# Will this change to a Trainium2 kernel pass its check?

The kernel runs 4 model parts in a row (eva02, gmlpl, whispd, pythia410) on the 8 cores of one Trainium2 chip. It is written with Tile and Bass and kept as a source tree under src/, which a build step joins into one file. The check builds it, runs it in the instruction-level simulator with the race detector on, and compares the outputs with a reference. The source before the change passes.

## The change

~~~diff
--- a/src/gmlpl/steps.py
+++ b/src/gmlpl/steps.py
@@ -10,6 +10,7 @@
     with Section(env, f"gmlp_in_{wave}") as s:
         prime(env, s, k, Act.Gelu_apprx_tanh)
         v = project.GateHalf(env, s, p, k, w)
+        warm(env, s, k, 2)
         used = []
         def ahead():
             v.biases()
@@ -36,7 +37,7 @@
         ps_done, mv = shared_stats.collect(env, s, k, w.st_all, w.mv, w.n, 6, c.EPS)
         s.keep(ps_done, pairs[3])
         done = between(s)
-        warm(env, s, k, 2)
+        warm(env, s, k, 4)
         wait(env.nc.tensor, done)
         env.fill.put(s, 3, (7, 3, 2))
         warm(env, s, k, 1)
@@ -53,7 +54,9 @@
             s.keep(t, w.part)
 def finish(env, k, p, wave, x, pair):
     with Section(env, f"gmlp_out_{wave}") as s:
-        output.own_rows(env, s, p, k, p.w[wave], x, pair)()
+        rest = output.own_rows(env, s, p, k, p.w[wave], x, pair)
+        warm(env, s, k, 5)
+        rest()
 def store(env, w):
     rows = slice(w.tokens.start, w.tokens.stop)
     env.nc.sync.dma_start(out=env.outs[1][rows, :].rearrange("(i p) d -> i p d", p=128), in_=env.y1[w.tiles[0]:w.tiles[-1] + 1])
--- a/src/whispd/cross_attention.py
+++ b/src/whispd/cross_attention.py
@@ -3,6 +3,7 @@
 from src.common.arena import BF16
 from src.common.env import AX
 from src.common.section import wait
+from src.common.warm import warm
 from src.whispd import config as c
 def attend(env, s, p, k, queries):
     nc, a = env.nc, env.arena
@@ -16,6 +17,7 @@
             mm = nc.tensor.matmul(a.pair(h, 384, c.T)[:, i, :], lhsT=p.q[g][r:r + 64, :], rhs=p.ckt[g][r:r + 64, i * 384:(i + 1) * 384], start=True, stop=True)
         scored.append(s.pe(mm))
     env.fill.put(s, 1, hold=True)
+    warm(env, s, k, 2)
     for h in range(c.HEADS):
         ps = a.pair(h, 384, c.T)
         wait(nc.vector, scored[h])
--- a/src/whispd/steps.py
+++ b/src/whispd/steps.py
@@ -17,6 +17,7 @@
         t = row_norm(env, s, [p.ln[0]], [(p.xb[:], p.xn[:], None)], c.EPS)
         s.keep(t, p.xb, p.xn)
         env.fill.put(s, len(env.fill.left), (7, 5))
+        warm(env, s, k, 4)
 def self_attend(env, k, p):
     with Section(env, "whisp_self") as s:
         ready = turn(env, s, p, k, p.xn, p.ht, (4, 6), "g_a", "b_a", None)
@@ -32,6 +33,7 @@
         seed_rows(env, s, Halves(env.arena, 0, c.T, 384), [(k.ones[:, :c.T], p.brow[0]), (k.ident[:c.T, :c.T], p.xb)])
         warm(env, s, k, 3)
         s.keep(self_attention.turn_mix(env, s, p, k, 5), p.mixt)
+        warm(env, s, k, 2)
         s.keep(s.now("pe"), p.brow[0], p.xb, k.ones, env.arena.pairs[0])
         beside(s)
 def cross_attend(env, k, p):
@@ -43,11 +45,13 @@
         t = norm_sum(env, s, p.ln[1], ps, ticks, p.hi, p.xn)
         env.fill.put(s, 2, (7, 5))
         ready = turn(env, s, p, k, p.xn, p.ht, (4, 6), "g_c", "b_c", t)
+        warm(env, s, k, 1)
         low = low_part(env, s, ps, p.hi, p.lo)
         s.keep(ready, p.xn)
         prime(env, s, k, Act.Exp)
         qs, = heads_t(env, s, p, p.ht, ready, (p.q, p.wcq, (2, 3), "b_cq", 0.125, None))
         s.keep(s.now("pe"), p.wcq, p.ht)
+        warm(env, s, k, 1)
         cross_attention.attend(env, s, p, k, [qs, low, ready])
 def join(env, k, p, other):
     a = env.arena
@@ -88,6 +92,7 @@
 def finish(env, k, p):
     with Section(env, "whisp_out") as s:
         ps = Halves(env.arena, 0, c.OWN, 384)
+        warm(env, s, k, 4)
         ticks = add_rows(env, s, k, ps, p.land, 1, c.OWN)
         s.keep(ticks[-1], p.land, k.picks[c.OWN][0])
         copy_halves(env, s, ps, ticks, p.y2own)
~~~

## Review

The change adds calls of warm in src/gmlpl/steps.py, src/whispd/steps.py and src/whispd/cross_attention.py, the last with a new import from src.common.warm. Which bank does warm write, what does it read, and which semaphore or tick does it touch?

~~~text
$ cat -n src/common/warm.py | sed -n '1,70p'
1	from src.common.section import wait
2	BANK = 7
3	def warm(env, s, k, n):
4	    if not n:
5	        return None
6	    from_ident = k.ident[:].unsqueeze(1).to_broadcast([128, 4, 128])
7	    wait(env.nc.tensor, s.used.get(BANK))
8	    for _ in range(n):
9	        mm = env.nc.tensor.matmul(env.arena.bank(BANK), lhsT=k.ident[:], rhs=from_ident, start=True, stop=True)
10	    t = s.pe(mm)
11	    s.keep(t, k.ident, *env.arena.homes([BANK]))
12	    return t
13	def prime(env, s, k, func):
14	    wait(env.nc.scalar, s.primed)
15	    s.primed = s.act(env.nc.scalar.activation(out=k.prime[:], in_=k.ones[:, :1], func=func))
16	    s.keep(s.primed, k.prime, k.ones)
17	class Fill:
18	    def __init__(self, env):
19	        self.env, self.first, self.left, self.held = env, [], [], []
20	    def add(self, work, needs=False):
21	        self.left.append((work, needs))
22	    def urge(self, work):
23	        self.first.append((work, False))
24	    def put(self, s, n=1, banks=(BANK,), hold=False):
25	        found = bool(self.first or self.left)
26	        for i in range(min(n, len(self.first) + len(self.left))):
27	            bank = banks[i % len(banks)]
28	            work, needs = (self.first or self.left).pop(0)
29	            self.settle(s, None if needs else bank)
30	            wait(self.env.nc.tensor, *(s.used.values() if needs else [s.used.get(bank)]))
31	            body = work(s, bank)
32	            next(body)
33	            self.held.append((bank, body))
34	            if not hold:
35	                self.settle(s, bank)
36	        return found
37	    def settle(self, s, bank=None):
38	        for held in [h for h in self.held if bank in (None, h[0])]:
39	            self.held.remove(held)
40	            try:
41	                next(held[1])
42	            except StopIteration as stop:
43	                s.used[held[0]] = stop.value
44	                s.keep(stop.value, *self.env.arena.homes([held[0]]))
~~~

What stands around the first four of the five insertion points in src/whispd/steps.py, and which pairs or banks are live there?

~~~text
$ cat -n src/whispd/steps.py | sed -n '1,80p'
1	from concourse.mybir import ActivationFunctionType as Act
2	from src.common.norm import row_norm
3	from src.common.own import Halves, add_rows, copy_halves, seed_rows
4	from src.common.section import Section, wait
5	from src.common.warm import prime, warm
6	from src.whispd import config as c
7	from src.whispd import cross_attention, enter, ffn, self_attention
8	from src.whispd.block import back, heads_t, low_part, norm_sum, turn
9	TO_OWNERS = "R (S a) n -> S (R a) n"
10	TO_ALL = "R a n -> S (R a) n"
11	def enter_rows(env, k, p, bias, pair, idle=0):
12	    with Section(env, "whisp_enter") as s:
13	        warm(env, s, k, idle)
14	        enter.own_rows(env, s, p, k, bias, pair)
15	def self_norm(env, k, p):
16	    with Section(env, "whisp_norm") as s:
17	        t = row_norm(env, s, [p.ln[0]], [(p.xb[:], p.xn[:], None)], c.EPS)
18	        s.keep(t, p.xb, p.xn)
19	        env.fill.put(s, len(env.fill.left), (7, 5))
20	def self_attend(env, k, p):
21	    with Section(env, "whisp_self") as s:
22	        ready = turn(env, s, p, k, p.xn, p.ht, (4, 6), "g_a", "b_a", None)
23	        warm(env, s, k, 1)
24	        s.keep(ready, p.xn)
25	        prime(env, s, k, Act.Exp)
26	        keys, queries = self_attention.project(env, s, p, k, ready)
27	        wait(env.nc.tensor, ready)
28	        self_attention.masks(env, s, p, k, (0, 1))
29	        self_attention.attend(env, s, p, k, keys, queries)
30	def cross_enter(env, k, p, beside):
31	    with Section(env, "whisp_cross_in") as s:
32	        seed_rows(env, s, Halves(env.arena, 0, c.T, 384), [(k.ones[:, :c.T], p.brow[0]), (k.ident[:c.T, :c.T], p.xb)])
33	        warm(env, s, k, 3)
34	        s.keep(self_attention.turn_mix(env, s, p, k, 5), p.mixt)
35	        s.keep(s.now("pe"), p.brow[0], p.xb, k.ones, env.arena.pairs[0])
36	        beside(s)
37	def cross_attend(env, k, p):
38	    a = env.arena
39	    with Section(env, "whisp_cross") as s:
40	        ps = Halves(a, 0, c.T, 384)
41	        ticks = back(env, s, ps, p.mixt, p.wo, None)
42	        s.keep(ticks[-1], p.mixt, p.wo)
43	        t = norm_sum(env, s, p.ln[1], ps, ticks, p.hi, p.xn)
44	        env.fill.put(s, 2, (7, 5))
45	        ready = turn(env, s, p, k, p.xn, p.ht, (4, 6), "g_c", "b_c", t)
46	        low = low_part(env, s, ps, p.hi, p.lo)
47	        s.keep(ready, p.xn)
48	        prime(env, s, k, Act.Exp)
49	        qs, = heads_t(env, s, p, p.ht, ready, (p.q, p.wcq, (2, 3), "b_cq", 0.125, None))
50	        s.keep(s.now("pe"), p.wcq, p.ht)
51	        cross_attention.attend(env, s, p, k, [qs, low, ready])
52	def join(env, k, p, other):
53	    a = env.arena
54	    with Section(env, "whisp_join") as s:
55	        prime(env, s, k, Act.Exp)
56	        env.fill.put(s, 2, (7, 6))
57	        ps = Halves(a, 0, c.OWN, 384)
58	        mine = k.own[c.OWN][:]
59	        seed_rows(env, s, ps, [(k.ones[:, :c.OWN], p.brow[1]), (mine, p.hi), (mine, p.lo)])
60	        def beside():
61	            prime(env, s, k, Act.Gelu_apprx_tanh)
62	            env.fill.put(s, 1)
63	        u = cross_attention.weigh(env, s, p, 4, cross_attention.join(env, s, p, k, beside))
64	        ticks = back(env, s, ps, p.cmixt, p.wco, u)
65	        s.keep(ticks[-1], p.cmixt, p.wco, p.brow[1], p.hi, p.lo, k.own[c.OWN], k.ones)
66	        t = norm_sum(env, s, p.ln[2], ps, ticks, p.oh, p.xn2)
67	        env.fill.put(s, len(env.fill.left), (6, 7))
68	        low = low_part(env, s, ps, p.oh, p.ol)
69	        other.out(s, 5, other.stats(s))
70	        s.keep(t, p.xn2)
71	        s.keep(low, a.pairs[0])
72	def feed_forward(env, k, p, beside):
73	    with Section(env, "whisp_ffn") as s:
74	        ready = turn(env, s, p, k, p.xn, p.ht, (4, 6), "g_m", "b_m", None)
75	        beside(s)
76	        warm(env, s, k, 3)
77	        s.keep(s.now("pe"), p.xn)
78	        prime(env, s, k, Act.Gelu_apprx_tanh)
79	        hid = ffn.up(env, s, p, (0, 1, 2), ready)
80	        warm(env, s, k, 2)
~~~

Lines 3-12 of warm.py show warm writing bank 7 after s.used.get(7) and leaving s.used unchanged; put with hold=True leaves its second half unissued. Hazards: held bank 7 overwritten in cross_attention, bank 7 inside a live pair, and changed PE counts. What does attend do with bank 7 after the hold?

~~~text
$ cat -n src/whispd/cross_attention.py | sed -n '1,75p'
1	from concourse.mybir import AluOpType as Alu
2	from concourse.mybir import ActivationFunctionType as Act
3	from src.common.arena import BF16
4	from src.common.env import AX
5	from src.common.section import wait
6	from src.whispd import config as c
7	def attend(env, s, p, k, queries):
8	    nc, a = env.nc, env.arena
9	    stats = p.pay[:, c.COLS // 2:]
10	    out = a.bank(6, c.COLS, c.T).rearrange("p (h e) -> p h e", h=c.HEADS)
11	    scored, expd, turned, copied, valued = [], [], [], [], []
12	    wait(nc.tensor, queries)
13	    for h in range(c.HEADS):
14	        g, r = c.head_rows(h)
15	        for i in range(2):
16	            mm = nc.tensor.matmul(a.pair(h, 384, c.T)[:, i, :], lhsT=p.q[g][r:r + 64, :], rhs=p.ckt[g][r:r + 64, i * 384:(i + 1) * 384], start=True, stop=True)
17	        scored.append(s.pe(mm))
18	    env.fill.put(s, 1, hold=True)
19	    for h in range(c.HEADS):
20	        ps = a.pair(h, 384, c.T)
21	        wait(nc.vector, scored[h])
22	        top = s.dve(nc.vector.tensor_reduce(out=stats[:, h:h + 1], in_=ps, axis=AX.XY, op=Alu.max, negate=True))
23	        wait(nc.scalar, top)
24	        expd.append(s.act(nc.scalar.activation(out=p.cp[h][:].rearrange("p (i n) -> p i n", i=2), in_=ps, func=Act.Exp, bias=stats[:, h:h + 1], accum_out=stats[:, 3 + h:4 + h])))
25	    env.fill.settle(s)
26	    def turn(h):
27	        pt = a.bank16(2 * h, c.ST * c.T).rearrange("p (s t) -> p s t", s=c.ST)
28	        wait(nc.tensor, expd[h])
29	        for i in range(c.ST):
30	            tr = nc.tensor.transpose(pt[:, i, :], p.cp[h][:, i * 128:(i + 1) * 128], k.ident[:c.T, :c.T])
31	        turned.append(s.pe(tr))
32	        wait(nc.vector, turned[h], valued[h - 2] if h > 1 else None)
33	        copied.append(s.dve(nc.vector.tensor_copy(p.cpt[h % 2][:], pt)))
34	    def values(h):
35	        wait(nc.tensor, copied[h])
36	        for i in range(c.ST):
37	            mm = nc.tensor.matmul(out[:, h, :], lhsT=p.cpt[h % 2][:, i, :], rhs=p.cv[:, i, h * 64:(h + 1) * 64], start=i == 0, stop=i == c.ST - 1)
38	        valued.append(s.pe(mm))
39	    turn(0), turn(1), values(0), turn(2), values(1), values(2)
40	    wait(nc.vector, expd)
41	    r = s.dve(nc.vector.reciprocal(p.sum[:], stats[:, 3:6]))
42	    wait(nc.vector, r, valued[-1])
43	    done = s.dve(nc.vector.tensor_tensor(out=p.pay[:, :c.COLS // 2].bitcast(BF16).rearrange("p (h e) -> p h e", h=c.HEADS), in0=out, in1=p.sum[:].unsqueeze(2).to_broadcast([c.T, c.HEADS, 64]), op=Alu.mult))
44	    s.keep(valued[-1], *p.q, *p.ckt, p.cv, *p.cp, *p.cpt, k.ident)
45	    s.keep(done, p.pay, p.sum, *a.pairs[:4])
46	    return done
47	def join(env, s, p, k, beside):
48	    nc = env.nc
49	    stats = p.pays[:, :, c.COLS // 2:].rearrange("p (i j) s -> p i j s", i=2)
50	    neg, tot = stats[:, :, :, 0:3], stats[:, :, :, 3:6]
51	    view = lambda i, n: p.fm[:, i, :n * 12].rearrange("p (i j s) -> p i j s", i=n, j=4)
52	    low, w, den = view(0, 1), view(1, 2), view(2, 1)
53	    both = [c.OWN, 2, 4, 3]
54	    def dve(inst):
55	        t = s.dve(inst)
56	        wait(nc.vector, t)
57	        return t
58	    dve(nc.vector.tensor_tensor(out=low, in0=neg[:, 0:1], in1=neg[:, 1:2], op=Alu.min))
59	    t = dve(nc.vector.tensor_tensor(out=w, in0=low.to_broadcast(both), in1=neg, op=Alu.subtract))
60	    wait(nc.scalar, t)
61	    wait(nc.vector, s.act(nc.scalar.activation(out=p.fm[:, 1, :], in_=p.fm[:, 1, :], func=Act.Exp)))
62	    beside()
63	    dve(nc.vector.tensor_tensor(out=w, in0=w, in1=tot, op=Alu.mult))
64	    dve(nc.vector.tensor_tensor(out=den, in0=w[:, 0:1], in1=w[:, 1:2], op=Alu.add))
65	    dve(nc.vector.reciprocal(p.fm[:, 3, :12], p.fm[:, 2, :12]))
66	    dve(nc.vector.tensor_tensor(out=w, in0=w, in1=view(3, 1).to_broadcast(both), op=Alu.mult))
67	    shape = [c.OWN, 24, c.OWN]
68	    done = s.dve(nc.vector.tensor_tensor(out=p.share[:], in0=k.ident[:c.OWN, :c.OWN].unsqueeze(1).to_broadcast(shape), in1=p.fm[:, 1, :].unsqueeze(2).to_broadcast(shape), op=Alu.mult))
69	    s.keep(done, p.fm, k.ident)
70	    return done
71	def weigh(env, s, p, bank, ready):
72	    nc = env.nc
73	    ps = env.arena.bank(bank, c.KT * c.OWN).rearrange("p (k t) -> p k t", k=c.KT)
74	    wait(nc.tensor, ready)
75	    for n in range(12):
~~~

The warm definition also showed that Fill.put consumes queued work, so its effect depends on what is still queued. Which lines add, urge, put or settle fill work, and with which banks?

~~~text
$ grep -rnE 'fill\.|[Ff]ill\(|hold=' src
src/gmlpl/steps.py:41:        env.fill.put(s, 3, (7, 3, 2))
src/gmlpl/pieces.py:10:            env.fill.add(lambda s, bank, kt=kt: self.turn(s, bank, kt))
src/gmlpl/pieces.py:12:            env.fill.add(lambda s, bank, i=i: self.gate(s, bank, i), needs=i == 0)
src/gmlpl/pieces.py:14:            env.fill.add(lambda s, bank, m=m: self.main(s, bank, m))
src/gmlpl/pieces.py:68:            fill.add(lambda s, bank, m=m: self.mix(s, bank, m))
src/gmlpl/pieces.py:71:                fill.add(lambda s, bank, i=i, h=h: self.partial(s, bank, i, h), needs=i + h == 0)
src/schedule.py:72:    env.fill.urge(g.cols.piece(env, k.ident))
src/schedule.py:157:        eva.pieces(env, k, len(env.fill.left))
src/schedule.py:175:        stream, env.fill = Stream(env), Fill(env)
src/common/warm.py:24:    def put(self, s, n=1, banks=(BANK,), hold=False):
src/common/section.py:38:            self.env.fill.settle(self)
src/whispd/source.py:8:            fill.add(lambda s, bank, kt=kt: self.turn(s, bank, kt))
src/whispd/source.py:10:            fill.add(lambda s, bank, g=g, halves=halves: self.keys(s, bank, g, halves), needs=halves == (0,))
src/whispd/source.py:12:            fill.add(lambda s, bank, i=i: self.values(s, bank, i))
src/whispd/steps.py:19:        env.fill.put(s, len(env.fill.left), (7, 5))
src/whispd/steps.py:44:        env.fill.put(s, 2, (7, 5))
src/whispd/steps.py:56:        env.fill.put(s, 2, (7, 6))
src/whispd/steps.py:62:            env.fill.put(s, 1)
src/whispd/steps.py:67:        env.fill.put(s, len(env.fill.left), (6, 7))
src/whispd/cross_attention.py:18:    env.fill.put(s, 1, hold=True)
src/whispd/cross_attention.py:25:    env.fill.settle(s)
src/pythia410/steps.py:13:        env.fill.put(s, 3, (7, 5, 3)) or warm(env, s, k, 8)
src/pythia410/steps.py:16:        env.fill.put(s, len(env.fill.left))
src/eva02/steps.py:58:            env.fill.put(s, n, banks)
src/eva02/steps.py:130:            env.fill.put(s, 2)
src/eva02/steps.py:143:        env.fill.put(s, 2)
src/eva02/own.py:26:        env.fill.put(s, 2, (7, 4))
src/eva02/attention.py:65:        if u % 3 == 0 or self.env.fill.left:
src/eva02/attention.py:92:            self.env.fill.urge(self.rows.pop(0))
src/eva02/attention.py:122:            self.env.fill.put(self.s) or warm(self.env, self.s, self.k, self.warmers)
src/eva02/attention.py:131:        self.env.fill.put(self.s)
src/eva02/attention.py:136:        self.env.fill.put(self.s, 2, (7, 6))
src/eva02/attention.py:139:            self.env.fill.urge(cols)
src/eva02/attention.py:141:        self.env.fill.put(self.s, len(columns), (6, 7))
src/eva02/attention.py:148:        self.env.fill.put(self.s, len(self.env.fill.first), (7, 6, 1, 0))
src/eva02/pieces.py:9:            fill.add(lambda s, bank, j=j: self.turn_hidden(s, bank, j))
src/eva02/pieces.py:12:                fill.add(lambda s, bank, i=i, h=h: self.down_half(s, bank, i, h), needs=i + h == 0)
src/eva02/pieces.py:15:            fill.add(lambda s, bank, h=h: self.down_half(s, bank, self.w.n - 1, h))
~~~

The grep showed Fill built in src/schedule.py. In what order are the sections issued, and what fill work is queued before each?

~~~text
$ cat -n src/schedule.py | sed -n '40,119p'
40	    e.cols2.clear(env)
41	    w.cols.clear(env)
42	    eload.first(env, e, stream)
43	    wload.mask(env, w)
44	    wload.source(env, w, stream)
45	    eload.second(env, e, stream)
46	    eva.project(env, k, e, pipe)
47	    Source(env, w, k, env.fill)
48	    eload.third(env, e, stream)
49	    wload.small(env, w, stream)
50	    with meet(env, "a", ea.land[:]) as m:
51	        eva.attend(env, pipe, 4, turn_over=(e.cols2.piece(env, k.ident), w.cols.piece(env, k.ident, ("b_q0", 4, 0.125))))
52	        m.scatter(ea.part[:], a=16)
53	    gload.win(env, g, stream, after=ea.land)
54	    k.select(env)
55	    with meet(env, "a", *[r[:] for r in ea.rows]) as m:
56	        eva.attend(env, pipe, 3)
57	        eva.own_rows(env, k, e, pipe)
58	        for part in ea.xn:
59	            m.gather(part[:], SPREAD, a=16)
60	    gload.rows(env, g, stream, after=ea.rows[-1])
61	    wload.attention_weights(env, w, stream)
62	    with meet(env, "b", eb.land[:]) as m:
63	        eva.attend(env, pipe)
64	        m.scatter(eb.part[:], a=16)
65	    with meet(env, "a", ea.st_all[:]) as m:
66	        eva.gate_and_sums(env, k, e, 2)
67	        m.gather(ea.st_rows[:], stats_of(ea.st_all))
68	    eva.low(env, e, "a")
69	    with meet(env, "b", eb.rows[0][:]) as m:
70	        eva.own_norm(env, k, e, "b", 2)
71	        m.gather(eb.xn[0][:], SPREAD, a=16)
72	    env.fill.urge(g.cols.piece(env, k.ident))
73	    eva.pieces(env, k, 4, (7, 7, 6, 0), warmers=4)
74	    with meet(env, "a", ea.land[:]) as m:
75	        eva.down(env, k, e, "a")
76	        m.scatter(ea.part[:], a=16)
77	    eva.gate_and_seeds(env, k, e, 1)
78	    gload.wout(env, g, stream, after=eb.ht)
79	    with meet(env, "a", *[r[:] for r in ga.rows], env.y0[0:2]) as m:
80	        eva.finish(env, k, e, "a", 1, OwnNorm(env, ga))
81	        for part in ga.xn:
82	            m.gather(part[:], SPREAD, a=16)
83	        m.gather(ea.out[:], TO_DRAM, a=16)
84	    last = LastSlot(env, e, k, eb, 1)
85	    with meet(env, "b", eb.st_all[:]) as m:
86	        eva.gate(env, k, e, "b", [1], (0, 2))
87	        eva.gate_last(env, last)
88	        gmlp.project_in(env, k, g, "a", last.finish)
89	        m.gather(eb.st_rows[:], stats_of(eb.st_all))
90	    with meet(env, "a", ga.st_all[:]) as m:
91	        m.gather(ga.st_rows[:], stats_of(ga.st_all))
92	    wenter.residual_rows(env, w)
93	    eva.store(env, ea)
94	    wload.output_weights(env, w, stream, "o", after=ga.st_all)
95	    pload.down(env, q, stream, 0)
96	    gmlp.project_main(env, k, g, "a")
97	    eva.collect_hidden(env, k, e, "b")
98	    down = EvaPieces(env, e, k, eb)
99	    down.down(env.fill)
100	    with meet(env, "a", w.land[:, 0, :], ga.land[:], w.xb[:], env.y1[0:2], eb.land[:, 0:2, :], w.mg[:]) as m:
101	        gmlp.mix(env, k, g, lambda s: normalize(env, s, eb, None))
102	        m.scatter(g.part3[:], whisp.TO_OWNERS, a=wc.OWN)
103	        gmlp.partials(env, k, g)
104	        m.scatter(ga.part[:], a=16)
105	        whisp.enter_rows(env, k, w, g.bout, 1)
106	        m.gather(w.y1[:], whisp.TO_ALL)
107	        eva.pieces(env, k, 2, (7, 5))
108	        gmlp.finish(env, k, g, "a", ea.out, 1)
109	        m.gather(ga.out[:], TO_DRAM, a=16)
110	        whisp.self_norm(env, k, w)
111	        m.scatter(eb.part[:, 0:2, :], a=16)
112	        whisp.self_attend(env, k, w)
113	        wload.ffn_weights(env, w, stream, after=w.ht)
114	        pload.keys(env, q, stream, pcache.CHUNKS[:3])
115	        m.gather(w.mix[:], STATS)
116	    down.rest(env.fill)
117	    enter = Enter(env, g, k, gb)
118	    with meet(env, "a", gb.rows[0][:], w.pays[:]) as m:
119	        norm = OwnNorm(env, gb)
~~~

Line 18 of cross_attention.py holds a fill in its default bank while lines 19-24 run, and line 25 settles it. The shown lines of src/schedule.py stop at line 119, before whisp_cross; down.rest on line 116 feeds the queue. What is queued and consumed before cross_attend?

~~~text
$ cat -n src/schedule.py | sed -n '116,190p'
116	    down.rest(env.fill)
117	    enter = Enter(env, g, k, gb)
118	    with meet(env, "a", gb.rows[0][:], w.pays[:]) as m:
119	        norm = OwnNorm(env, gb)
120	        eva.finish(env, k, e, "b", 2, norm)
121	        whisp.cross_enter(env, k, w, lambda s: norm.apply(s, eb.out, None))
122	        m.gather(gb.xn[0][:], SPREAD, a=16)
123	        whisp.cross_attend(env, k, w)
124	        m.scatter(w.pay[:], "R (S a) n -> S a R n", a=wc.OWN)
125	    wload.output_weights(env, w, stream, "co", after=w.mixt)
126	    pload.keys(env, q, stream, pcache.CHUNKS[3:])
127	    pload.down(env, q, stream, 1)
128	    pload.attention_weights(env, q, stream, after=w.pays)
129	    with meet(env, "a", w.xn[:], gb.st_all[:]) as m:
130	        whisp.join(env, k, w, enter)
131	        m.gather(w.xn2[:], whisp.TO_ALL)
132	        m.gather(gb.st_rows[:], stats_of(gb.st_all))
133	    pload.up(env, q, stream)
134	    pload.values(env, q, stream, 1, after=w.xn)
135	    pload.bias_rows(env, q, stream)
136	    gmlp.store(env, ga)
137	    eva.columns(env, k, q.cols)
138	    pythia.turn_keys(env, k, q, pcache.CHUNKS[:3], warmers=3)
139	    with meet(env, "a", w.land[:, 0, :], eb.land[:, 2:3, :], w.y[:]) as m:
140	        whisp.feed_forward(env, k, w, lambda s: pcache.clear(env, s, q))
141	        m.scatter(w.pd[:], whisp.TO_OWNERS, a=wc.OWN)
142	        m.scatter(eb.part[:, 2:3, :], a=16)
143	        whisp.seed_finish(env, k, w)
144	        gmlp.norm_gate(env, k, g, "b")
145	        pythia.turn_keys(env, k, q, pcache.CHUNKS[3:], (4, 5), (0, 1, 2))
146	        whisp.finish(env, k, w)
147	        m.gather(w.y2own[:], whisp.TO_ALL)
148	    pload.values(env, q, stream, 0, after=w.y)
149	    with meet(env, "b", env.y0[2:5]) as m:
150	        eva.finish_rest(env, k, e, 1)
151	        m.gather(eb.out[:], TO_DRAM, a=16)
152	    pcache.tables(env, q)
153	    GmlpPieces(env, g, k, gb).output(env.fill)
154	    eva.pieces(env, k, 3)
155	    with meet(env, "a", gb.land[:], q.land[:, 0, :], env.y1[2:4], q.y[:]) as m:
156	        pythia.tokens(env, k, q, w.y)
157	        eva.pieces(env, k, len(env.fill.left))
158	        m.scatter(gb.part[:], a=16)
159	        whisp.store(env, w)
160	        eva.store(env, eb)
161	        pythia.attend(env, k, q, lambda s: own_rows(env, s, g, k, gb, eb.out, 1))
162	        m.scatter(q.part[:], whisp.TO_OWNERS, a=pc.OWN)
163	        m.gather(gb.out[:], TO_DRAM, a=16)
164	        pythia.finish(env, k, q)
165	        m.gather(q.yown[:], whisp.TO_ALL)
166	    gmlp.store(env, gb)
167	    pythia.store(env, q)
168	def run(tc, ins, outs):
169	    env = Env(tc, ins, outs, ZONES)
170	    nc = env.nc
171	    env.y0 = nc.dram_tensor("y0_all", [ec.SLOTS, 128, ec.D], dt.bfloat16)
172	    env.y1 = nc.dram_tensor("y1_all", [gc.TILES, 128, gc.D], dt.bfloat16)
173	    with tc.manual_schedule(engines=ORDERED):
174	        k = Constants(env, env.arena["const"])
175	        stream, env.fill = Stream(env), Fill(env)
176	        e, g = EvaPlan(env, k), GmlpPlan(env, k)
177	        env.block_diagonal = env.arena["wave_a"].end - 9216
178	        w = WhispPlan(env, k)
179	        q = PythiaPlan(env, k)
180	        program(env, k, stream, e, g, w, q)
~~~

The grep placed the eva fill works added by fill.add in src/eva02/pieces.py. How many pieces does rest add, where do they yield, and which tick does the second half wait for?

~~~text
$ cat -n src/eva02/pieces.py | sed -n '1,60p'
1	from concourse.mybir import ActivationFunctionType as Act
2	from src.common.section import wait
3	from src.eva02 import config as c
4	class Pieces:
5	    def __init__(self, env, p, k, w):
6	        self.env, self.nc, self.p, self.k, self.w = env, env.nc, p, k, w
7	    def down(self, fill):
8	        for j in range(c.FFK):
9	            fill.add(lambda s, bank, j=j: self.turn_hidden(s, bank, j))
10	        for i in range(self.w.n - 1):
11	            for h in range(2):
12	                fill.add(lambda s, bank, i=i, h=h: self.down_half(s, bank, i, h), needs=i + h == 0)
13	    def rest(self, fill):
14	        for h in range(2):
15	            fill.add(lambda s, bank, h=h: self.down_half(s, bank, self.w.n - 1, h))
16	    def turn_hidden(self, s, bank, j):
17	        nc, p, w = self.nc, self.p, self.w
18	        ps = self.env.arena.bank16(bank, w.n * 128, c.FFW)
19	        for i in range(w.n):
20	            tr = nc.tensor.transpose(ps[:, i * 128:(i + 1) * 128], w.hid[:, i, j * c.FFW:(j + 1) * c.FFW], self.k.ident[:])
21	        t = s.pe(tr)
22	        yield
23	        wait(nc.scalar, t)
24	        u = s.act(nc.scalar.activation(out=w.hidt[:, j, :], in_=ps, func=Act.Identity, scale=p.cols2("g_hid", j), bias=p.cols2("b_hid", j)))
25	        s.keep(t, w.hid, self.k.ident)
26	        s.keep(u, w.hidt, p.cols2.cols)
27	        return u
28	    def down_half(self, s, bank, i, h):
29	        nc, p, w, cols = self.nc, self.p, self.w, slice(h * 512, (h + 1) * 512)
30	        ps = self.env.arena.bank(bank)
31	        for j in range(c.FFK):
32	            mm = nc.tensor.matmul(ps, lhsT=w.hidt[:, j, i * 128:(i + 1) * 128], rhs=p.wdown[:, j, cols], start=j == 0, stop=j == c.FFK - 1)
33	        t = s.pe(mm)
34	        yield
35	        wait(nc.scalar, t)
36	        u = s.act(nc.scalar.copy(w.part[:, i, cols], ps))
37	        s.keep(t, w.hidt, p.wdown)
38	        s.keep(u, w.part)
39	        return u
~~~

warm.py takes wait from src.common.section. How are ticks counted, and is a tick a semaphore value or a fixed count?

~~~text
$ cat -n src/common/section.py | sed -n '1,75p'
1	from collections import namedtuple
2	Tick = namedtuple("Tick", "line n")
3	class Line:
4	    def __init__(self, tc, name, step=1):
5	        self.sem, self.step, self.n = tc.alloc_semaphore(name), step, 0
6	    def mark(self, inst):
7	        inst.then_inc(self.sem, self.step)
8	        self.n += self.step
9	        return Tick(self, self.n)
10	    @property
11	    def now(self):
12	        return Tick(self, self.n)
13	def flat(ticks):
14	    for t in ticks:
15	        if isinstance(t, (list, tuple)) and not isinstance(t, Tick):
16	            yield from flat(t)
17	        elif t is not None:
18	            yield t
19	def wait(engine, *ticks):
20	    top = {}
21	    for t in flat(ticks):
22	        if t.n > top.get(t.line, 0):
23	            top[t.line] = t.n
24	    for line, n in top.items():
25	        engine.wait_ge(line.sem, n)
26	class Section:
27	    def __init__(self, env, name):
28	        self.env, self.name, self.done = env, name, {}
29	        self.lines, self.kept, self.used, self.primed = env.lines, {}, {}, None
30	    def __enter__(self):
31	        for line in self.lines.values():
32	            line.n = 0
33	        self.guard = self.env.tc.tile_critical(name=self.name, done=self.done)
34	        self.guard.__enter__()
35	        return self
36	    def __exit__(self, *error):
37	        if error[0] is None:
38	            self.env.fill.settle(self)
39	            for (_, line), (ap, n) in self.kept.items():
40	                self.done.setdefault((line.sem, n), []).append(ap)
41	            for line in self.lines.values():
42	                if line.n:
43	                    self.done.setdefault((line.sem, line.n), [])
44	        return self.guard.__exit__(*error)
45	    def pe(self, inst):
46	        return self.lines["pe"].mark(inst)
47	    def act(self, inst):
48	        return self.lines["act"].mark(inst)
49	    def dve(self, inst):
50	        return self.lines["dve"].mark(inst)
51	    def pool(self, inst):
52	        return self.lines["pool"].mark(inst)
53	    def now(self, name):
54	        return self.lines[name].now
55	    def keep(self, ticks, *tensors):
56	        for tick in flat([ticks]):
57	            for tensor in tensors:
58	                key = tensor.name, tick.line
59	                if tick.n > self.kept.get(key, (None, 0))[1]:
60	                    self.kept[key] = tensor[:], tick.n
~~~

cross_attention.py imports from src.common.arena. Which banks form each pair, and does bank 7 lie within pair 3?

~~~text
$ cat -n src/common/arena.py | sed -n '1,60p'
1	from concourse import mybir
2	BF16, F32, U8 = mybir.dt.bfloat16, mybir.dt.float32, mybir.dt.uint8
3	WIDTH = {BF16: 2, F32: 4, U8: 1}
4	BASE = 16512
5	TOP = 229312
6	HOME = (0, 0, 1, 1, 2, 2, 3, 4)
7	class Zone:
8	    def __init__(self, nc, name, start, end):
9	        self.nc, self.name, self.start, self.end, self.at, self.high = nc, name, start, end, start, start
10	    def take(self, name, shape, dtype=BF16):
11	        size = WIDTH[dtype]
12	        for n in shape[1:]:
13	            size *= n
14	        size = (size + 31) // 32 * 32
15	        assert self.at + size <= self.end, f"zone {self.name}: {name} needs {size} bytes, {self.end - self.at} left"
16	        tensor = self.nc.alloc_sbuf_tensor_at(name, list(shape), dtype, offset=self.at)
17	        self.at += size
18	        self.high = max(self.high, self.at)
19	        return tensor
20	    def rewind(self, to=None):
21	        self.at = self.start if to is None else to
22	class Arena:
23	    def __init__(self, nc, zones):
24	        self.nc = nc
25	        assert nc.sbuf_base <= BASE
26	        self.slab = nc.alloc_sbuf_tensor("arena", [128, TOP - nc.sbuf_base], U8)
27	        at, self.zones = BASE, {}
28	        for name, size in zones:
29	            self.zones[name] = Zone(nc, name, at, at + size)
30	            at += size
31	        assert at <= TOP, f"zones reach {at - TOP} bytes past the end"
32	        self.pairs = [nc.alloc_psum_tensor(f"banks{i}", [128, 1 + (i < 3), 512], F32) for i in range(5)]
33	    def __getitem__(self, name):
34	        return self.zones[name]
35	    def homes(self, banks):
36	        return [self.pairs[i] for i in sorted({HOME[b] for b in banks})]
37	    def bank(self, i, n=512, rows=128):
38	        return self.pairs[HOME[i]][:rows, i % 2 if i < 6 else 0, :n]
39	    def bank16(self, i, n=1024, rows=128):
40	        return self.pairs[HOME[i]][:].bitcast(BF16)[:rows, i % 2 if i < 6 else 0, :n]
41	    def pair(self, i, n=512, rows=128):
42	        return self.pairs[i][:rows, :, :n]
~~~

eva02/pieces.py lines 13-15 add two down_half works; section.py line 38 settles at exit; arena.py line 6 puts bank 7 alone in pairs[4]. Enter is built at schedule.py line 117: which works does it queue, and what do its second halves read?

~~~text
$ cat -n src/gmlpl/pieces.py | sed -n '1,80p'
1	from concourse.mybir import AluOpType as Alu
2	from concourse.mybir import ActivationFunctionType as Act
3	from src.common.section import wait
4	from src.common.shared_stats import turn_out
5	from src.gmlpl import config as c
6	class Enter:
7	    def __init__(self, env, p, k, w):
8	        self.env, self.nc, self.p, self.k, self.w, self.made = env, env.nc, p, k, w, []
9	        for kt in range(0, c.KT, 2):
10	            env.fill.add(lambda s, bank, kt=kt: self.turn(s, bank, kt))
11	        for i in range(w.n):
12	            env.fill.add(lambda s, bank, i=i: self.gate(s, bank, i), needs=i == 0)
13	        for m in range(c.CK):
14	            env.fill.add(lambda s, bank, m=m: self.main(s, bank, m))
15	    def turn(self, s, bank, kt):
16	        nc, p, w = self.nc, self.p, self.w
17	        ps = self.env.arena.bank16(bank, 4 * 128).rearrange("p (j n) -> p j n", j=2)
18	        for j in range(2):
19	            for b in range(2):
20	                tr = nc.tensor.transpose(ps[:, j, b * 128:(b + 1) * 128], w.rows[0][:, b, (kt + j) * 128:(kt + j + 1) * 128], self.k.ident[:])
21	        t = s.pe(tr)
22	        yield
23	        wait(nc.scalar, t)
24	        for j in range(2):
25	            u = s.act(nc.scalar.activation(out=w.ht[:, kt + j, :], in_=ps[:, j, :], func=Act.Identity, scale=p.cols("g_a", kt + j), bias=p.cols("b_a", kt + j)))
26	        s.keep(t, *w.rows, self.k.ident)
27	        s.keep(u, w.ht, p.cols.cols)
28	        return u
29	    def gate(self, s, bank, i):
30	        nc, p, w = self.nc, self.p, self.w
31	        ps = self.env.arena.bank(bank, c.CH)
32	        nc.tensor.matmul(ps, lhsT=self.k.ones[:], rhs=p.bv[:], start=True, stop=False)
33	        for kt in range(c.KT):
34	            mm = nc.tensor.matmul(ps, lhsT=w.ht[:, kt, i * 128:(i + 1) * 128], rhs=p.win[:, kt, 1, :], start=False, stop=kt == c.KT - 1)
35	        t = s.pe(mm)
36	        yield
37	        wait(nc.scalar, t)
38	        u = s.act(nc.scalar.activation(out=p.v[w.tiles[i]][:], in_=ps, func=Act.Gelu_apprx_tanh))
39	        s.keep(t, w.ht, p.win, p.bv, self.k.ones)
40	        s.keep(u, p.v[w.tiles[i]])
41	        self.made.append(u)
42	        return u
43	    def main(self, s, bank, m):
44	        nc, p, w = self.nc, self.p, self.w
45	        ps = self.env.arena.bank(bank, w.n * 128)
46	        for kt in range(c.KT):
47	            mm = nc.tensor.matmul(ps, lhsT=p.win[:, kt, 0, m * 128:(m + 1) * 128], rhs=w.ht[:, kt, :], start=kt == 0, stop=kt == c.KT - 1)
48	        t = s.pe(mm)
49	        yield
50	        wait(nc.scalar, t)
51	        u = s.act(nc.scalar.activation(out=w.u[:, m, :], in_=ps, func=Act.Gelu_apprx_tanh, bias=p.cols("b_u", m)))
52	        s.keep(t, w.ht, p.win)
53	        s.keep(u, w.u, p.cols.cols)
54	        return u
55	    def stats(self, s):
56	        for i, tile in enumerate(self.w.tiles):
57	            wait(self.nc.vector, self.made[i])
58	            t = s.dve(self.nc.vector.bn_stats(out=self.w.vst[:, i, :], in_=self.p.v[tile][:]))
59	            s.keep(t, self.p.v[tile])
60	        return t
61	    def out(self, s, bank, ready):
62	        s.keep(turn_out(self.env, s, self.k, self.w.vst, self.w.st_rows, bank, ready), *self.env.arena.homes([bank]))
63	class Pieces:
64	    def __init__(self, env, p, k, w):
65	        self.env, self.nc, self.p, self.k, self.w = env, env.nc, p, k, w
66	    def output(self, fill):
67	        for m in range(c.CK):
68	            fill.add(lambda s, bank, m=m: self.mix(s, bank, m))
69	        for i in range(self.w.n):
70	            for h in range(2):
71	                fill.add(lambda s, bank, i=i, h=h: self.partial(s, bank, i, h), needs=i + h == 0)
72	    def mix(self, s, bank, m):
73	        nc, p, w = self.nc, self.p, self.w
74	        t0, t1, last = w.tokens.start, w.tokens.stop, w.tiles[-1]
75	        ps = self.env.arena.bank(bank, t1 - t0)
76	        nc.tensor.matmul(ps, lhsT=self.k.ones[:], rhs=p.bpos[:, t0:t1], start=True, stop=False)
77	        for j in range(last + 1):
78	            lo = max(t0, j * 128)
79	            mm = nc.tensor.matmul(ps[:, lo - t0:], lhsT=p.v[j][:, m * 128:(m + 1) * 128], rhs=p.wt[:, j, lo:t1], start=False, stop=j == last)
80	        t = s.pe(mm)
~~~

The ACT read of a held Enter.turn waits for its own tick t, as gmlpl/pieces.py lines 21-25 show. The held Enter.turn's ACT read after t and the two warm matmuls in PE have no printed wait between them. What do the docs state of the race detector?

~~~text
$ grep -rnE 'race detect|data race|Race detect|race-detect|detect_race|race condition' docs
(library or docs, not printed)
~~~

docs/trainium-docs/memories/02-psum.md is the page for PSUM conflicts. Does an ACT read unordered with a PE write in one bank count as a race there?

~~~text
$ cat -n docs/trainium-docs/memories/02-psum.md | sed -n '180,215p'
(library or docs, not printed)
~~~

The PSUM page answers yes: unordered accesses of two engines to one bank and quadrant are reported by the detector. The held Enter.turn has its ACT read of bank 7 after wait t, while the two new warm matmuls write that bank later in PE with no wait on that read. Does the check report a data race?

## Verdict

1. The change adds warm calls, each writing bank 7, alone in pairs[4] (arena.py lines 6, 32).
2. At cross_attention.py line 18 a fill is held: its PE part is issued, its ACT part waits for settle at line 25. schedule.py line 116 queues two down_half works and line 117 the Enter works, turns first; whispd/steps.py line 44 takes two. The held work is Enter.turn kt=0, if the queue was empty at schedule.py line 116, as the put at whispd/steps.py line 19 makes it.
3. Before, nothing on PE wrote bank 7 between the transposes and the ACT read. Now warm writes it twice there. Its wait is s.used.get(7) (warm.py line 7), the tick of the earlier settled fill, since settle sets s.used only once the second half is issued (warm.py lines 37-43).
4. The ACT read waits for t (gmlpl/pieces.py lines 21-25), which precedes warm. No wait orders warm's write with that read. The transposes are likely overwritten too, so wrong values would follow if the detector were silent, but it reports unordered PSUM accesses.
5. No other put holds a fill (the grep shows hold=True only in attend), so any fill put ahead of another added warm is settled before it; in whispd/steps.py Halves uses a pair, turn banks 4 and 6, turn_mix bank 5. Ticks are counted at build (section.py lines 6-9), so counts shift together. How shared_stats.collect behaves was not read: open, light.
6. Heaviest: step 4, a data race.

Forecast: data race.

## The check

~~~text
tile_stack_eva02_gmlpl_whispd_pythia410.py: 50 modules, 2813 lines
E   concourse.bass_interp.WorkerRaceCondition: Worker process crashed during simulation: 2 (exit code 1), 3 (exit code 1), 5 (exit code 1), 6 (exit code 1), 7 (exit code 1), 8 (exit code 1)
E   Worker 2 raised bass_rust.PsumBankConflict: PSUM bank conflict (core 1): Activation READ(banks4) and the earlier PE WRITE(banks4) both use PSUM bank 7, partitions 0-31, and nothing orders them: the earlier instruction is PE instruction #858 and engine Activation is only synchronized with PE instructions through #856. Two engines may not access one 2048-byte PSUM bank within the same 32-partition quadrant at the same time, reads included and whether or not their bytes overlap (here partitions 0-127 on PE and 0-127 on Activation): the bank is one single-ported RAM per partition and the hardware does not arbitrate. On trn2 the NEFF runs to completion and NRT reports TRAINIUM_NC_ERROR_TYPE_PSUM_COLLISION (NRT_EXEC_COMPLETED_WITH_ERR, code 1004), a colliding read can return corrupted data and a colliding Activation or DVE write is mostly dropped; measured for every pairing of a PE write, an Activation read or write and a DVE read or write in one block, clean across quadrants and across banks. Order the two with a semaphore wait, or put them on different banks. (neuron-cc's scheduler f
E   Prior Instruction I-2603 :  PE Matmult out=[dt.float32@banks4_set:[[512, 128], [1, 512]]] in=[dt.bfloat16@timed_kernel/ident_96_set:[[128, 128], [0, 4], [1, 128]], dt.bfloat16@timed_kernel/ident_96_set:[[128, 128], [1, 128]]] start_tensor_calc=True stop_tensor_calc=True tile_size=(128, 128) tile_position=(0, 0)  update:S[line_pe]++1 layer=timed_kernel
E   Current Instruction I-2617 : ACT Activation wait:S[collective_5_88]>=16 out=[dt.bfloat16@timed_kernel/g_ht_b_251_set:[[1536, 128], [1, 256]]] in=[dt.bfloat16@banks4_set:[[1024, 128], [1, 256]], dt.float32@timed_kernel/g_cols_229_set+6:[[15, 128], [1, 1]], dt.float32@timed_kernel/g_cols_229_set:[[15, 128], [1, 1]], 0] func=ActivationFunctionType.Identity  update:S[line_act]++1 layer=timed_kernel
E   Prior WRITE AP: PhysicalAccessPattern(ap=[[512, 128], [1, 512]], offset=0, dtype=dt.float32, dynamic_ap_info=None, memref='banks4', memsetref='banks4_set', shape_register=None, bass_ap=None)
E   Current READ AP: PhysicalAccessPattern(ap=[[1024, 128], [1, 256]], offset=0, dtype=dt.bfloat16, dynamic_ap_info=None, memref='banks4', memsetref='banks4_set', shape_register=None, bass_ap=None)
E   Prior Instruction Traceback:
E     File "test_sim_stack_eva02_gmlpl_whispd_pythia410.py", line 1161, in test_tile_stack_eva02_gmlpl_whispd_pythia410
E       _rtest()
E     File "test_sim_stack_eva02_gmlpl_whispd_pythia410.py", line 867, in test_tile_stack_eva02_gmlpl_whispd_pythia410
E       _ret = tile_stack_eva02_gmlpl_whispd_pythia410_kernel(tc, ins, outs)
E     File "src/main.py:9, in tile_stack_eva02_gmlpl_whispd_pythia410_kernel
E       schedule__run(tc, ins, outs)
E     File "src/schedule.py:180, in schedule__run
E       schedule__program(env, k, stream, e, g, w, q)
E     File "src/schedule.py:123, in schedule__program
E       whispd_steps__cross_attend(env, k, w)
E     File "src/whispd/steps.py:55, in whispd_steps__cross_attend
E       whispd_cross_attention__attend(env, s, p, k, [qs, low, ready])
E     File "src/whispd/cross_attention.py:20, in whispd_cross_attention__attend
E       common_warm__warm(env, s, k, 2)
E     File "src/common/warm.py:9, in common_warm__warm
E       mm = env.nc.tensor.matmul(env.arena.bank(common_warm__BANK), lhsT=k.ident[:], rhs=from_ident, start=True, stop=True)
E   Current Instruction Traceback:
E     File "test_sim_stack_eva02_gmlpl_whispd_pythia410.py", line 1161, in test_tile_stack_eva02_gmlpl_whispd_pythia410
E       _rtest()
E     File "test_sim_stack_eva02_gmlpl_whispd_pythia410.py", line 867, in test_tile_stack_eva02_gmlpl_whispd_pythia410
E       _ret = tile_stack_eva02_gmlpl_whispd_pythia410_kernel(tc, ins, outs)
E     File "src/main.py:9, in tile_stack_eva02_gmlpl_whispd_pythia410_kernel
E       schedule__run(tc, ins, outs)
E     File "src/schedule.py:180, in schedule__run
E       schedule__program(env, k, stream, e, g, w, q)
E     File "src/schedule.py:123, in schedule__program
E       whispd_steps__cross_attend(env, k, w)
E     File "src/whispd/steps.py:55, in whispd_steps__cross_attend
E       whispd_cross_attention__attend(env, s, p, k, [qs, low, ready])
E     File "src/whispd/cross_attention.py:27, in whispd_cross_attention__attend
E       env.fill.settle(s)
E     File "src/common/warm.py:41, in settle
E       next(held[1])
E     File "src/gmlpl/pieces.py:25, in turn
E       u = s.act(nc.scalar.activation(out=w.ht[:, kt + j, :], in_=ps[:, j, :], func=gmlpl_pieces__Act.Identity, scale=p.cols("g_a", kt + j), bias=p.cols("b_a", kt + j)))
E   (The other workers' errors are in this exception's `raised`, and on stderr.)
1 failed
~~~

## Finding the cause

The check confirmed it: Activation's read of bank 7 in turn meets PE #858, a new warm, while ordered only through #856. shared_stats stayed unread: which banks does collect or turn_out use near the other new warm calls?

~~~text
$ cat -n src/common/shared_stats.py | sed -n '1,60p'
1	from src.common.arena import F32
2	from src.common.norm import STATS, power
3	from src.common.section import wait
4	def turn_out(env, s, k, st, rows, bank, ready, free=None):
5	    nc = env.nc
6	    n = st.shape[1] * STATS
7	    ps = env.arena.bank(bank, 128, n)
8	    wait(nc.tensor, ready, free)
9	    turned = s.pe(nc.tensor.transpose(ps, st[:].rearrange("p n s -> p (n s)"), k.ident32[:]))
10	    s.keep(turned, st, k.ident32)
11	    wait(nc.vector, turned)
12	    t = s.dve(nc.vector.tensor_copy(rows[:], ps))
13	    s.keep(t, rows)
14	    return t
15	def landing(zone, name, n):
16	    cols = n * STATS
17	    return zone.take(name, [8 * cols, 128] if 8 * cols <= 128 else [cols, 8, 128], F32)
18	def pattern(everyone):
19	    return "R p f -> S (R p) f" if len(everyone.shape) == 2 else "R p f -> S p R f"
20	def collect(env, s, k, everyone, mv, n, bank, eps, free=None):
21	    nc = env.nc
22	    cols = n * STATS
23	    flat = env.arena.bank(bank, 8 * cols)
24	    ps = flat.rearrange("p (r s) -> p r s", r=8)
25	    wait(nc.tensor, free)
26	    if len(everyone.shape) == 2:
27	        tr = nc.tensor.transpose(flat, everyone[:], k.ident32[:8 * cols, :8 * cols])
28	    else:
29	        for r in range(8):
30	            tr = nc.tensor.transpose(ps[:, r, :], everyone[:, r, :], k.ident32[:cols, :cols])
31	    t = s.pe(tr)
32	    s.keep(t, everyone, k.ident32)
33	    wait(nc.vector, t)
34	    for i in range(n):
35	        t = s.dve(nc.vector.bn_aggr(out=mv[:, i, :], in_=ps[:, :, i * STATS:(i + 1) * STATS]))
36	    done = power(env, s, mv[:, :, 1], eps, k.power[:].to_broadcast([128, n]), t)
37	    s.keep(done, k.power)
38	    return t, done
~~~

The message leads to cross_attention.py lines 20 and 27 in the changed file. What is the present text around the hold, so that warm can be placed ahead of the held work?

~~~text
$ cat -n src/whispd/cross_attention.py | sed -n '12,34p'
12	    scored, expd, turned, copied, valued = [], [], [], [], []
13	    wait(nc.tensor, queries)
14	    for h in range(c.HEADS):
15	        g, r = c.head_rows(h)
16	        for i in range(2):
17	            mm = nc.tensor.matmul(a.pair(h, 384, c.T)[:, i, :], lhsT=p.q[g][r:r + 64, :], rhs=p.ckt[g][r:r + 64, i * 384:(i + 1) * 384], start=True, stop=True)
18	        scored.append(s.pe(mm))
19	    env.fill.put(s, 1, hold=True)
20	    warm(env, s, k, 2)
21	    for h in range(c.HEADS):
22	        ps = a.pair(h, 384, c.T)
23	        wait(nc.vector, scored[h])
24	        top = s.dve(nc.vector.tensor_reduce(out=stats[:, h:h + 1], in_=ps, axis=AX.XY, op=Alu.max, negate=True))
25	        wait(nc.scalar, top)
26	        expd.append(s.act(nc.scalar.activation(out=p.cp[h][:].rearrange("p (i n) -> p i n", i=2), in_=ps, func=Act.Exp, bias=stats[:, h:h + 1], accum_out=stats[:, 3 + h:4 + h])))
27	    env.fill.settle(s)
28	    def turn(h):
29	        pt = a.bank16(2 * h, c.ST * c.T).rearrange("p (s t) -> p s t", s=c.ST)
30	        wait(nc.tensor, expd[h])
31	        for i in range(c.ST):
32	            tr = nc.tensor.transpose(pt[:, i, :], p.cp[h][:, i * 128:(i + 1) * 128], k.ident[:c.T, :c.T])
33	        turned.append(s.pe(tr))
34	        wait(nc.vector, turned[h], valued[h - 2] if h > 1 else None)
~~~

shared_stats.py shows turn_out and collect use the bank they are given; the printed calls pass 6 to collect (the diff of gmlpl/steps.py) and 5 through Enter.out to turn_out (whispd/steps.py line 69). The present text has the hold at line 19 and warm at line 20. Does the kernel pass once warm stands before the hold?

The message names an Activation read of bank 7 in Enter.turn (gmlpl/pieces.py line 25) and PE #858, a matmul of warm, with Activation synchronized through PE #856. cross_attention.py line 19 issues the transposes of the held work into bank 7 and leaves its read for settle at line 27. The added line 20 then writes bank 7 twice (#857 and #858 by the count) before that read is issued. s.used[7] is recorded in settle (warm.py line 43), so warm's wait at warm.py line 7 covers the previous fill and not the held one, and the read waits for the transposes' own tick. The change's line `warm(env, s, k, 2)` after the hold set it off; ahead of the hold, warm waits for the settled fill, and PE order puts the transposes after warm.

~~~diff
--- a/src/whispd/cross_attention.py
+++ b/src/whispd/cross_attention.py
@@ -16,8 +16,8 @@
         for i in range(2):
             mm = nc.tensor.matmul(a.pair(h, 384, c.T)[:, i, :], lhsT=p.q[g][r:r + 64, :], rhs=p.ckt[g][r:r + 64, i * 384:(i + 1) * 384], start=True, stop=True)
         scored.append(s.pe(mm))
+    warm(env, s, k, 2)
     env.fill.put(s, 1, hold=True)
-    warm(env, s, k, 2)
     for h in range(c.HEADS):
         ps = a.pair(h, 384, c.T)
         wait(nc.vector, scored[h])
~~~

The kernel likely passes: both warm matmuls of attend precede the held transposes in PE, whose tick the Activation read waits for, and bank 7 gets no later write before settle. The other added warm calls follow settled fills or precede bank 7 work, so no further conflict is expected.

~~~text
tile_stack_eva02_gmlpl_whispd_pythia410.py: 50 modules, 2813 lines
Relative error of output 0 in the simulator: 5.331e-03
Relative error of output 1 in the simulator: 6.434e-03
Relative error of output 2 in the simulator: 7.831e-03
Relative error of output 3 in the simulator: 8.290e-03
1 passed
~~~

The fix was run again with one part left out at a time (lines of the changed kernel):
- src/whispd/cross_attention.py:19: not needed, the check passes without it.
- src/whispd/cross_attention.py:20: needed, the last part left.

What is left of the fix, which passes:

~~~diff
--- a/src/whispd/cross_attention.py
+++ b/src/whispd/cross_attention.py
@@ -17,7 +17,6 @@
             mm = nc.tensor.matmul(a.pair(h, 384, c.T)[:, i, :], lhsT=p.q[g][r:r + 64, :], rhs=p.ckt[g][r:r + 64, i * 384:(i + 1) * 384], start=True, stop=True)
         scored.append(s.pe(mm))
     env.fill.put(s, 1, hold=True)
-    warm(env, s, k, 2)
     for h in range(c.HEADS):
         ps = a.pair(h, 384, c.T)
         wait(nc.vector, scored[h])
~~~

## Why

In src/whispd/cross_attention.py, attend calls env.fill.put with hold=True, which issues the transposes of Enter.turn into bank 7 (tensor banks4) and leaves their Activation read to env.fill.settle. The change put warm between the two, and warm writes bank 7 by matmul. The read waits for the tick of the transposes, and warm waits for s.used[7], which gets the held work's tick in settle, so neither wait orders warm's matmuls with that read. The check raised PsumBankConflict: the write was PE #858, while Activation was synchronized with PE through #856. With warm moved ahead of the put the kernel passed, and with that warm left out it passed too.

In these runs, a bank 7 matmul of warm between a held fill's put and its settle failed, while versions with no warm between that put and settle passed.

Read before the verdict: src/common/warm.py:1-70, src/whispd/steps.py:1-80, src/whispd/cross_attention.py:1-75, src/schedule.py:40-119, src/schedule.py:116-190, src/eva02/pieces.py:1-60, src/common/section.py:1-75, src/common/arena.py:1-60, src/gmlpl/pieces.py:1-80, docs/trainium-docs/memories/02-psum.md:180-215.
